# Will this change to a Trainium2 kernel pass its check?

The kernel runs 4 model parts in a row (deberta, fastc, griffin, zamba) on the 8 cores of one Trainium2 chip. It is written with Tile and Bass and kept as a source tree under src/, which a build step joins into one file. The check builds it, runs it in the instruction-level simulator with the race detector on, and compares the outputs with a reference. The source before the change passes.

## The change

~~~diff
--- a/src/griffin/plan.py
+++ b/src/griffin/plan.py
@@ -55,7 +55,7 @@
     "yt0": (59680, [P, 256], BF16),
     "yt1": (60192, [P, 256], BF16),
     "y0": (42656, [P, 2, P], BF16),
-    "y1": (13504, [P, 2, P], BF16),
+    "y1": (27648, [P, 2, P], BF16),
 }
 def loads(ins):
     w = lambda n: ins["griffin_w_" + n]
--- a/src/schedule.py
+++ b/src/schedule.py
@@ -125,16 +125,16 @@
         za_enter.run(g)
         for h, y in enumerate((r.y0, r.y1)):
             x.gather(h, y[:], "R p q d -> S p q R d")
-    tables.fetch(g, ACT.Exp)
     za_mix.run(g)
     za_close.residual(g)
     sp.dma_start(out=g.outs[2][:, :], in_=g.y_all[2][:, :, :].rearrange("t r d -> t (r d)"))
     flat = lambda t: t[:]
     with Exchange(g.tc, [z.all_sums2[:], z.outs0[:], z.outs1[:]]) as x:
-        za_close.squares(g)
-        x.gather(0, z.sums2[:], "R p q -> S p R q")
         for q, out in enumerate((z.out0, z.out1)):
             za_close.project(g, q)
+            if q == 0:
+                za_close.squares(g)
+                x.gather(0, z.sums2[:], "R p q -> S p R q")
             x.scatter(1 + q, out[:], "R p S c -> S p R c")
     za_close.root(g)
     y3 = [g.y_all[3][q * 128 : (q + 1) * 128, :, :] for q in range(2)]
--- a/src/zamba/close.py
+++ b/src/zamba/close.py
@@ -22,22 +22,23 @@
     nc, z = g.nc, g.zamba
     summed, moved, kept = g.sem.pe[0], g.sem.act[0], g.sem.dve[0]
     out, banks = ((z.out0, (0, 1, 2, 3)), (z.out1, (5, 6, 7, 4)))[q]
-    w = [stream.slot(g, W_O + i) for i in range(2)]
+    w, mg = [stream.slot(g, W_O + i) for i in range(2)], (z.mg0, z.mg1, z.mg2, z.mg3)
     done = {
-        (summed, 4): [z.mg[:], *(s[:] for s in w)],
+        (summed, 4): [*(t[:] for t in mg), *(s[:] for s in w)],
         (moved, 2): [out[:], *g.arena.held(banks[0], banks[2])],
         (kept, 2): [out[:], *g.arena.held(banks[1], banks[3])],
     }
     with g.tc.tile_critical(name=f"za_out{q}", done=done):
+        for h in range(HEADS):
+            for n in range(4):
+                at = h % 2 * D + n * 512
+                last = nc.tensor.matmul(g.arena.bank(banks[n]), lhsT=mg[h][:, q * 128 : (q + 1) * 128], rhs=w[h // 2][:, at : at + 512], start=h == 0, stop=h == HEADS - 1)
+                if h == HEADS - 1:
+                    last.then_inc(summed, 1)
         for n in range(4):
-            bank = g.arena.bank(banks[n])
-            for h in range(HEADS):
-                at = h % 2 * D + n * 512
-                last = nc.tensor.matmul(bank, lhsT=z.mg[:, h, q * 128 : (q + 1) * 128], rhs=w[h // 2][:, at : at + 512], start=h == 0, stop=h == HEADS - 1)
-            last.then_inc(summed, 1)
             engine, copy, sem = (nc.vector, nc.vector.tensor_copy, kept) if n % 2 else (nc.scalar, nc.scalar.copy, moved)
             engine.wait_ge(summed, n + 1)
-            copy(out[:, 2 * n : 2 * n + 2, :], bank.rearrange("p (s c) -> p s c", s=2)).then_inc(sem, 1)
+            copy(out[:, 2 * n : 2 * n + 2, :], g.arena.bank(banks[n]).rearrange("p (s c) -> p s c", s=2)).then_inc(sem, 1)
 def root(g):
     z = g.zamba
     added, rooted = g.sem.dve[0], g.sem.pool[0]
--- a/src/zamba/enter.py
+++ b/src/zamba/enter.py
@@ -1,5 +1,6 @@
 from concourse import mybir
 from src.common import clock, stream
+from src.zamba import links
 from src.zamba.config import BLOCKS, EPS, GET, HEADS, IN, K, PUT, T, TAPS
 from src.zamba.plan import U_COLS, W_U, W_Z
 ACT, ALU, AXIS = mybir.ActivationFunctionType, mybir.AluOpType, mybir.AxisListType
@@ -25,28 +26,34 @@
     pool.tensor_tensor(root, root, g.c.root[:].to_broadcast([128, 2]), ALU.pow).then_inc(rooted, 1)
 def run(g):
     nc, z, arena = g.nc, g.zamba, g.arena
-    made, swept, spread, timed = g.sem.pe[:4]
-    curved, softened = g.sem.act[:2]
-    added, scaled, stepped = g.sem.dve[:3]
+    made, swept, spreads, timed, linked, turned = g.sem.pe[:6]
+    curved, softened, faded = g.sem.act[:3]
+    added, scaled, stepped, masked, gapped, valued = g.sem.dve[:6]
     rooted = g.sem.pool[0]
     slots = [stream.slot(g, n) for n in (W_U, W_U + 1, W_Z, W_Z + 1)]
     done = {
         (made, 1 + BLOCKS + HEADS): [z.h[:], z.w_dt[:], *(s[:] for s in slots)],
         (swept, BLOCKS): [z.raw[:], z.taps[:]],
-        (spread, 1): [z.ones[:], g.c.ones[:]],
-        (curved, BLOCKS + 1): [z.u[:], z.gate[:], *arena.held(4, 5)],
+        (spreads, 3): [z.ones[:], g.c.ones[:], z.sel[:], z.dt[:]],
+        (curved, BLOCKS + 1): [z.u[:], z.gate[:]],
         (softened, 1): [z.rate[:]],
-        (added, 5): [z.all_sums[:], z.root[:], z.diag[:], g.c.eye32[:], *arena.held(6)],
+        (added, 5): [z.all_sums[:], z.root[:], z.diag[:]],
         (rooted, 1): [g.c.root[:]],
-        (scaled, 1 + BLOCKS + HEADS): [z.scale[:], z.gate[:], *arena.held(0, 2)],
+        (scaled, 1 + BLOCKS + HEADS): [z.scale[:], z.gate[:], *arena.held(0)],
         (timed, 1): [g.c.eye32[:]],
-        (stepped, 3): [z.step[:], z.one[:], z.dt[:], z.by[:], *arena.held(7)],
+        (stepped, 3): [z.step[:], z.one[:]],
+        (linked, 1): [],
+        (masked, 3): [z.link[:], z.tri[:], *arena.held(2)],
+        (gapped, 2 * HEADS): arena.held(6, 7),
+        (faded, HEADS): [z.fade[:]],
+        (turned, HEADS): [g.c.eye[:]],
+        (valued, 2 * HEADS): [z.v[:], z.by[:], *arena.held(4, 5)],
     }
     with g.tc.tile_critical(name="za_in", done=done):
         clock.keep(g, 7, 8)
         for n in range(4):
             make(g, n, slots, made, scaled)
-        scales(g, added, rooted, spread)
+        scales(g, added, rooted, spreads)
         take(g, 0, made, scaled)
         nc.scalar.wait_ge(scaled, 1)
         nc.scalar.activation(z.dt[:, 0, :], z.dt[:, 0, :], ACT.Softplus, bias=z.rate[:, 0:1]).then_inc(softened, 1)
@@ -58,6 +65,15 @@
                 make(g, n + 3, slots, made, scaled)
             if n == 3:
                 steps(g, softened, stepped, timed)
+            if n == 4:
+                links.links(g, curved, linked, masked)
+            if n == 5:
+                links.spread(g, stepped, spreads)
+            if 5 <= n < 5 + HEADS:
+                links.gaps(g, n - 5, spreads, gapped)
+            if n > BLOCKS:
+                links.values(g, n - 1 - BLOCKS, curved, turned, valued)
+                links.fade(g, n - 1 - BLOCKS, gapped, faded)
         nc.scalar.wait_ge(scaled, 1 + BLOCKS + HEADS)
         nc.scalar.activation(z.gate[:], z.gate[:], ACT.Silu).then_inc(curved, 1)
 def bank_of(g, n):
@@ -90,7 +106,7 @@
         out = z.gate[:, n - 1 - BLOCKS, :]
     dve.wait_ge(made, n + 1)
     dve.tensor_tensor(out, bank_of(g, n), scale, ALU.mult).then_inc(scaled, 1)
-def scales(g, added, rooted, spread):
+def scales(g, added, rooted, spreads):
     nc, z, bank = g.nc, g.zamba, g.arena.bank(6)[:, 0:T]
     root_of(g, z.all_sums[:], z.root[:], IN, EPS, added, rooted)
     nc.vector.wait_ge(rooted, 1)
@@ -99,8 +115,8 @@
     nc.tensor.wait_ge(added, 4)
     for q in range(2):
         last = nc.tensor.matmul(bank[:, q * 128 : (q + 1) * 128], lhsT=z.ones[:], rhs=z.diag[:, q, :], start=True, stop=True)
-    last.then_inc(spread, 1)
-    nc.vector.wait_ge(spread, 1)
+    last.then_inc(spreads, 1)
+    nc.vector.wait_ge(spreads, 1)
     nc.vector.tensor_copy(z.scale[:], bank).then_inc(added, 1)
     nc.vector.wait_ge(added, 5)
 def sweep(g, n, swept, scaled, curved):
--- /dev/null
+++ b/src/zamba/links.py
@@ -0,0 +1,45 @@
+from concourse import mybir
+from src.common.arena import BF16
+from src.zamba.config import GET, HEADS, PUT, T
+ACT, ALU = mybir.ActivationFunctionType, mybir.AluOpType
+def links(g, curved, linked, masked):
+    nc, z = g.nc, g.zamba
+    bank = g.arena.bank(3)[:, 0 : T + 128]
+    put, get = z.u[:, PUT, :], z.u[:, GET, :]
+    nc.tensor.wait_ge(curved, 2)
+    nc.tensor.matmul(bank[:, 0:T], lhsT=put[:, 0:128], rhs=get, start=True, stop=True)
+    nc.tensor.matmul(bank[:, T:], lhsT=put[:, 128:], rhs=get[:, 128:], start=True, stop=True).then_inc(linked, 1)
+    nc.vector.wait_ge(linked, 1)
+    for cols in (slice(0, 128), slice(T, T + 128)):
+        nc.vector.tensor_tensor(z.link[:, cols], bank[:, cols], z.tri[:], ALU.mult).then_inc(masked, 1)
+    nc.vector.tensor_copy(z.link[:, 128:T], bank[:, 128:T]).then_inc(masked, 1)
+def spread(g, stepped, spreads):
+    pe, z = g.nc.tensor, g.zamba
+    pe.wait_ge(stepped, 3)
+    for h in range(HEADS):
+        last = pe.matmul(g.arena.bank(6 + h // 2)[:, h % 2 * T : h % 2 * T + T], lhsT=z.sel[:, h, :], rhs=z.dt[:, 1, :], start=True, stop=True)
+        if h % 2:
+            last.then_inc(spreads, 1)
+def gaps(g, h, spreads, gapped):
+    dve, z = g.nc.vector, g.zamba
+    bank = g.arena.bank(6 + h // 2)[:, h % 2 * T : h % 2 * T + T]
+    dve.wait_ge(spreads, 2 + h // 2)
+    for q, (src, to) in enumerate(((bank, slice(0, T)), (bank[:, 128:], slice(T, T + 128)))):
+        dve.tensor_scalar(z.fade[:, h, to], src, z.by[:, 1, q, h : h + 1], 0.0, ALU.subtract, ALU.min).then_inc(gapped, 1)
+def fade(g, h, gapped, faded):
+    act, z = g.nc.scalar, g.zamba
+    act.wait_ge(gapped, 2 * h + 2)
+    act.activation(z.fade[:, h, :], z.fade[:, h, :], ACT.Exp).then_inc(faded, 1)
+def values(g, h, curved, turned, valued):
+    nc, z = g.nc, g.zamba
+    bank = g.arena.bank(4 + h % 2, BF16)[:, 0:T].rearrange("p (q e) -> p q e", q=2)
+    nc.tensor.wait_ge(curved, HEADS + 2)
+    if h >= 2:
+        nc.tensor.wait_ge(valued, 2 * (h - 1))
+    for q in range(2):
+        last = nc.tensor.transpose(bank[:, q, :], z.u[:, h, q * 128 : (q + 1) * 128], g.c.eye[:])
+    last.then_inc(turned, 1)
+    nc.vector.wait_ge(turned, h + 1)
+    for q in range(2):
+        nc.vector.tensor_scalar(z.v[:, h, q, :], bank[:, q, :], z.by[:, 0, q, h : h + 1], None, ALU.mult).then_inc(valued, 1)
+
--- a/src/zamba/mix.py
+++ b/src/zamba/mix.py
@@ -1,106 +1,54 @@
 from concourse import mybir
-from src.common.arena import BF16
-from src.zamba.config import GET, HEADS, PUT, T
+from src.zamba.config import HEADS, T
 from src.zamba.plan import G_O
 ACT, ALU = mybir.ActivationFunctionType, mybir.AluOpType
 def run(g):
-    nc, z, arena = g.nc, g.zamba, g.arena
-    linked, spread, turned, mixed = g.sem.pe[:4]
-    faded, squared, gained = g.sem.act[:3]
-    masked, gapped, weighed, valued, skipped = g.sem.dve[:5]
+    z, arena = g.zamba, g.arena
+    mixed = g.sem.pe[0]
+    squared, gained = g.sem.act[:2]
+    weighed, skipped = g.sem.dve[:2]
     gated = g.sem.pool[0]
     done = {
-        (linked, 1): [],
-        (masked, 3): [z.tri[:], *arena.held(3)],
-        (spread, HEADS): [z.sel[:], z.dt[:]],
-        (gapped, 2 * HEADS): arena.held(4, 5),
-        (faded, HEADS): [],
         (weighed, HEADS): [z.fade[:], z.link[:]],
-        (turned, HEADS): [z.u[:], g.c.eye[:]],
-        (valued, 2 * HEADS): [z.by[:], *arena.held(6)],
         (mixed, HEADS): [z.v[:], z.w[:]],
-        (skipped, HEADS): [z.u[:], z.skip[:], *arena.held(0)],
+        (skipped, HEADS): [z.u[:], z.skip[:], *arena.held(6, 7)],
         (gated, HEADS): [z.gate[:]],
         (squared, HEADS): [z.sq2[:]],
-        (gained, HEADS): [z.m[:], z.mg[:], z.cols[:]],
+        (gained, 1): [z.mg0[:]],
+        (gained, 2): [z.mg1[:]],
+        (gained, 3): [z.mg2[:]],
+        (gained, HEADS): [z.mg3[:], z.m[:], z.cols[:]],
     }
     with g.tc.tile_critical(name="za_mix", done=done):
-        gaps(g, 0, spread, weighed, gapped)
-        links(g, linked, masked)
-        for s in range(HEADS + 2):
+        for s in range(HEADS + 1):
             if s < HEADS:
-                if s:
-                    gaps(g, s, spread, weighed, gapped)
-                fade(g, s, gapped, faded)
-                values(g, s, turned, mixed, valued)
-            if 1 <= s <= HEADS:
-                weigh(g, s - 1, faded, masked, mixed, weighed)
-                mix(g, s - 1, weighed, valued, skipped, mixed)
-            if s >= 2:
-                finish(g, s - 2, mixed, skipped, gated, squared, gained)
-def links(g, linked, masked):
-    nc, z = g.nc, g.zamba
-    bank = g.arena.bank(3)[:, 0 : T + 128]
-    put, get = z.u[:, PUT, :], z.u[:, GET, :]
-    nc.tensor.matmul(bank[:, 0:T], lhsT=put[:, 0:128], rhs=get, start=True, stop=True)
-    nc.tensor.matmul(bank[:, T:], lhsT=put[:, 128:], rhs=get[:, 128:], start=True, stop=True).then_inc(linked, 1)
-    nc.vector.wait_ge(linked, 1)
-    for cols in (slice(0, 128), slice(T, T + 128)):
-        nc.vector.tensor_tensor(z.link[:, cols], bank[:, cols], z.tri[:], ALU.mult).then_inc(masked, 1)
-    nc.vector.tensor_copy(z.link[:, 128:T], bank[:, 128:T]).then_inc(masked, 1)
-def gaps(g, h, spread, weighed, gapped):
-    nc, z = g.nc, g.zamba
-    bank = g.arena.bank(4 + h % 2)[:, 0:T]
-    if h >= 2:
-        nc.tensor.wait_ge(gapped, 2 * (h - 1))
-    nc.tensor.matmul(bank, lhsT=z.sel[:, h, :], rhs=z.dt[:, 1, :], start=True, stop=True).then_inc(spread, 1)
-    nc.vector.wait_ge(spread, h + 1)
-    if h >= 2:
-        nc.vector.wait_ge(weighed, h - 1)
-    for q, (src, to) in enumerate(((bank, slice(0, T)), (bank[:, 128:], slice(T, T + 128)))):
-        nc.vector.tensor_scalar(z.fade[:, h % 2, to], src, z.by[:, 1, q, h : h + 1], 0.0, ALU.subtract, ALU.min).then_inc(gapped, 1)
-def fade(g, h, gapped, faded):
-    act, z = g.nc.scalar, g.zamba
-    act.wait_ge(gapped, 2 * h + 2)
-    act.activation(z.fade[:, h % 2, :], z.fade[:, h % 2, :], ACT.Exp).then_inc(faded, 1)
-def values(g, h, turned, mixed, valued):
-    nc, z = g.nc, g.zamba
-    bank = g.arena.bank(6, BF16)[:, 0:T].rearrange("p (q e) -> p q e", q=2)
-    if h:
-        nc.tensor.wait_ge(valued, 2 * h)
-    for q in range(2):
-        last = nc.tensor.transpose(bank[:, q, :], z.u[:, h, q * 128 : (q + 1) * 128], g.c.eye[:])
-    last.then_inc(turned, 1)
-    nc.vector.wait_ge(turned, h + 1)
-    if h >= 2:
-        nc.vector.wait_ge(mixed, h - 1)
-    for q in range(2):
-        nc.vector.tensor_scalar(z.v[:, h % 2, q, :], bank[:, q, :], z.by[:, 0, q, h : h + 1], None, ALU.mult).then_inc(valued, 1)
-def weigh(g, h, faded, masked, mixed, weighed):
+                weigh(g, s, mixed, weighed)
+                mix(g, s, weighed, skipped, mixed)
+            if s:
+                finish(g, s - 1, mixed, skipped, gated, squared, gained)
+def weigh(g, h, mixed, weighed):
     dve, z = g.nc.vector, g.zamba
-    dve.wait_ge(faded, h + 1)
-    dve.wait_ge(masked, 3)
     if h >= 2:
         dve.wait_ge(mixed, h - 1)
-    dve.tensor_tensor(z.w[:, h % 2, :], z.fade[:, h % 2, :], z.link[:], ALU.mult).then_inc(weighed, 1)
-def mix(g, h, weighed, valued, skipped, mixed):
+    dve.tensor_tensor(z.w[:, h % 2, :], z.fade[:, h, :], z.link[:], ALU.mult).then_inc(weighed, 1)
+def mix(g, h, weighed, skipped, mixed):
     pe, z = g.nc.tensor, g.zamba
-    bank = g.arena.bank(h % 2)[:, 0:T]
+    bank = g.arena.bank(6 + h % 2)[:, 0:T]
     pe.wait_ge(weighed, h + 1)
-    pe.wait_ge(valued, 2 * h + 2)
     if h >= 2:
         pe.wait_ge(skipped, h - 1)
-    pe.matmul(bank, lhsT=z.v[:, h % 2, 0, :], rhs=z.w[:, h % 2, 0:T], start=True, stop=False)
-    pe.matmul(bank[:, 128:], lhsT=z.v[:, h % 2, 1, :], rhs=z.w[:, h % 2, T:], start=False, stop=True).then_inc(mixed, 1)
+    pe.matmul(bank, lhsT=z.v[:, h, 0, :], rhs=z.w[:, h % 2, 0:T], start=True, stop=False)
+    pe.matmul(bank[:, 128:], lhsT=z.v[:, h, 1, :], rhs=z.w[:, h % 2, T:], start=False, stop=True).then_inc(mixed, 1)
 def finish(g, h, mixed, skipped, gated, squared, gained):
     nc, z, m = g.nc, g.zamba, g.zamba.m[:, h % 2, :]
     nc.vector.wait_ge(mixed, h + 1)
     if h >= 2:
-        nc.vector.wait_ge(gained, h - 1)
-    nc.vector.scalar_tensor_tensor(m, z.u[:, h, :], z.skip[:, h : h + 1], g.arena.bank(h % 2)[:, 0:T], ALU.mult, ALU.add).then_inc(skipped, 1)
+        nc.vector.wait_ge(squared, h - 1)
+    nc.vector.scalar_tensor_tensor(m, z.u[:, h, :], z.skip[:, h : h + 1], g.arena.bank(6 + h % 2)[:, 0:T], ALU.mult, ALU.add).then_inc(skipped, 1)
     nc.gpsimd.wait_ge(skipped, h + 1)
     nc.gpsimd.tensor_tensor(m, m, z.gate[:, h, :], ALU.mult).then_inc(gated, 1)
     nc.scalar.wait_ge(gated, h + 1)
+    out = (z.mg0, z.mg1, z.mg2, z.mg3)[h]
+    nc.scalar.activation(out[:], m, ACT.Copy, scale=z.cols[:, G_O + h : G_O + h + 1]).then_inc(gained, 1)
     nc.scalar.activation(z.sq2[:, h, :], m, ACT.Square).then_inc(squared, 1)
-    nc.scalar.activation(z.mg[:, h, :], m, ACT.Copy, scale=z.cols[:, G_O + h : G_O + h + 1]).then_inc(gained, 1)
 
--- a/src/zamba/plan.py
+++ b/src/zamba/plan.py
@@ -33,12 +33,15 @@
     "step": (5248, [HEADS, T], F32),
     "by": (6272, [P, 2, 2, HEADS], F32),
     "link": (6336, [P, T + 128], F32),
-    "fade": (7872, [P, 2, T + 128], F32),
-    "w": (10944, [P, 2, T + 128], BF16),
-    "v": (12480, [P, 2, 2, P], BF16),
+    "fade": (7872, [P, HEADS, T + 128], F32),
+    "w": (14016, [P, 2, T + 128], BF16),
+    "v": (15552, [P, HEADS, 2, P], BF16),
     "m": (18944, [P, 2, T], F32),
     "sq2": (20992, [P, HEADS, T], BF16),
-    "mg": (23040, [P, HEADS, T], BF16),
+    "mg0": (23040, [P, T], BF16),
+    "mg1": (23552, [P, T], BF16),
+    "mg2": (24064, [P, T], BF16),
+    "mg3": (24576, [P, T], BF16),
     "x": (25088, [P, 2, COLS], BF16),
     "y0": (26112, [P, COLS], BF16),
     "y1": (26624, [P, COLS], BF16),
~~~

## Review

The diff moves za_close.squares between the two projections, removes a table fetch before za_mix.run, and moves tile y1 in the griffin plan. This look reads src/schedule.py: in what order do the stages run, and where does y1 live?

~~~text
$ cat -n src/schedule.py | sed -n '1,80p'
1	from concourse import mybir
2	from src.common import stream, tables
3	from src.common.arena import BF16, WORK, recut
4	from src.common.exchange import Exchange
5	from src.deberta import attend as de_attend, ffn as de_ffn, load as de_load, mix as de_mix, plan as de_plan, project as de_project
6	from src.deberta.config import HALO, OWN, ROWS
7	from src.fastc import attend as fc_attend, close as fc_close, conv as fc_conv, half as fc_half, load as fc_load, plan as fc_plan, project as fc_project
8	from src.griffin import enter as gr_enter, load as gr_load, mlp as gr_mlp, plan as gr_plan, recur as gr_recur, rows as gr_rows
9	from src.griffin.config import CHUNKS, MAIN, TAIL_AT
10	from src.zamba import close as za_close, enter as za_enter, load as za_load, mix as za_mix, plan as za_plan
11	ACT = mybir.ActivationFunctionType
12	def place(g):
13	    g.loads = de_plan.loads(g.ins) | fc_plan.loads(g.ins) | gr_plan.loads(g.ins) | za_plan.loads(g.ins, g.c.pid)
14	    shift = lambda plan, by: {n: (at + by, *rest) for n, (at, *rest) in plan.items()}
15	    fc_at = max(de_plan.END, za_plan.END)
16	    gr_at = fc_at + fc_plan.END
17	    work = gr_at + gr_plan.END
18	    lay = lambda name, consts, at, plan: g.arena.lay(name, shift(consts, at) | shift(plan, work), WORK)
19	    g.deberta = lay("de", de_plan.CONSTS, 0, de_plan.WORK)
20	    g.fastc = lay("fc", fc_plan.CONSTS, fc_at, fc_plan.WORK)
21	    g.griffin = lay("gr", gr_plan.CONSTS, gr_at, gr_plan.WORK)
22	    g.zamba = lay("za", za_plan.CONSTS, 0, za_plan.WORK)
23	    dram = lambda name, shape: g.nc.dram_tensor(name, shape, BF16)
24	    g.y_all = [dram("y0_all", [8, OWN, 768]), dram("y1_all", [8, OWN, 512]), dram("y2_all", [512, 8, 128]), dram("y3_all", [256, 8, 256])]
25	def run(g):
26	    place(g)
27	    de_load.slots(g)
28	    de_load.run(g)
29	    fc_load.clear(g)
30	    gr_load.clear(g)
31	    fc_load.run(g)
32	    gr_load.run(g)
33	    deberta(g)
34	    fastc(g)
35	    griffin(g)
36	    zamba(g)
37	def deberta(g):
38	    d = g.deberta
39	    de_project.run(g)
40	    with Exchange(g.tc, [d.mixr[:]]) as x:
41	        de_attend.run(g)
42	        x.scatter(0, recut(d.mixt[:, 0:ROWS], [d.mixt[:].ap[0], [OWN, 8], [1, ROWS]]), "R p S a -> S p R a")
43	    tables.fetch(g, ACT.Gelu_apprx_tanh)
44	    de_mix.run(g)
45	    stream.feed(g, 5, 11, 1)
46	    fc_load.prepare(g)
47	    de_ffn.run(g)
48	    stream.feed(g, 12, 14)
49	    tables.fetch(g, ACT.Silu)
50	def fastc(g):
51	    d, f = g.deberta, g.fastc
52	    fc_half.run(g, 1)
53	    tables.fetch(g, ACT.Exp)
54	    za_load.run(g)
55	    with Exchange(g.tc, [f.kts[:], f.vs[0:OWN, :, :]]) as x:
56	        fc_project.keys(g)
57	        x.gather(0, f.own[:].rearrange("p k t -> p (k t)"), "R p f -> S p R f")
58	        x.gather(1, f.v[HALO : HALO + OWN, :], "R p f -> S p R f")
59	    fc_project.queries(g)
60	    with Exchange(g.tc, [g.y_all[0][:, :, :]]) as x:
61	        fc_attend.run(g)
62	        x.gather(0, d.y[HALO : HALO + OWN, :], "R p f -> S R p f")
63	    stream.feed(g, 15, 23, 2)
64	    tables.fetch(g, ACT.Sigmoid)
65	    fc_conv.run(g)
66	    stream.feed(g, 24, 25)
67	    fc_half.run(g, 2)
68	    stream.feed(g, 26, 26)
69	def griffin(g):
70	    f, r, sp = g.fastc, g.griffin, g.nc.sync
71	    for t in (r.u, r.tail_u):
72	        g.nc.gpsimd.memset(t[:, 0:3], 0.0)
73	    with Exchange(g.tc, [r.h[:]]) as x:
74	        fc_close.run(g)
75	        gr_enter.scale(g)
76	        x.gather(0, r.own[:].rearrange("p k t -> p (k t)"), "R p f -> S p R f")
77	    gr_load.prepare(g)
78	    tables.fetch(g, ACT.Gelu_apprx_tanh)
79	    lanes = (slice(0, 96), slice(96, 128))
80	    with Exchange(g.tc, [*(r.us[at, :, :] for at in lanes), g.y_all[1][:, :, :]]) as x:
~~~

Lines 15 to 22 place every WORK plan at the same base work, so griffin and zamba WORK tiles overlap in bytes, and lines 35 to 36 run griffin before zamba. y1 is a griffin tile gathered in the diff's hunk around za_enter. This look asks: what are the remaining steps, and which zamba stages run while y0 and y1 are still being written and gathered?

~~~text
$ cat -n src/schedule.py | sed -n '80,150p'
80	    with Exchange(g.tc, [*(r.us[at, :, :] for at in lanes), g.y_all[1][:, :, :]]) as x:
81	        gr_enter.run(g)
82	        for i, u in enumerate((r.uc[0:MAIN, :], r.tail_uc[TAIL_AT, :])):
83	            view = r.us[lanes[i], :, :].rearrange_multi_partition("(r q) k t -> r q k t", r=8)
84	            x.gather(i, u.rearrange_multi_partition("(q k) t -> q k t", k=CHUNKS), "R q k t -> S R q k t", view)
85	        x.gather(2, f.y[HALO : HALO + OWN, :], "R p f -> S R p f")
86	    stream.feed(g, 27, 28, 3)
87	    tables.fetch(g, ACT.Exp)
88	    za_load.prepare(g)
89	    za_load.join(g, 25)
90	    za_load.join(g, 26)
91	    gr_rows.residual(g)
92	    with Exchange(g.tc, [r.mixr[at, :, :] for at in lanes]) as x:
93	        gr_recur.run(g)
94	        for i, mix in enumerate((r.mix[0:MAIN, :], r.tail_mix[TAIL_AT, :])):
95	            view = r.mixr[lanes[i], :, :].rearrange_multi_partition("(r q) k a -> r q k a", r=8)
96	            x.scatter(i, mix.rearrange_multi_partition("(q k) (s a) -> q k s a", k=CHUNKS, s=8), "R q k S a -> S R q k a", view)
97	    za_load.join(g, 27)
98	    with Exchange(g.tc, [r.hs2[:], r.xts[:]]) as x:
99	        gr_rows.run(g)
100	        x.gather(0, r.ht[:].rearrange("p k t -> p (k t)"), "R p f -> S p R f")
101	        x.scatter(1, r.xt[:], "R p S a -> S p R a")
102	    tables.fetch(g, ACT.Gelu_apprx_tanh)
103	    za_load.join(g, 28)
104	    with Exchange(g.tc, [r.parts0[:]]) as x:
105	        gr_mlp.run(g, 0)
106	        x.scatter(0, r.part0[:], "R p S t -> S p R t")
107	    stream.feed(g, 29, 30, 4)
108	def zamba(g):
109	    r, z, sp = g.griffin, g.zamba, g.nc.sync
110	    g.nc.gpsimd.memset(z.raw[:, :, 0:3], 0.0)
111	    with Exchange(g.tc, [r.parts1[:], z.h[:], z.all_sums[:]]) as x:
112	        gr_mlp.run(g, 1)
113	        x.scatter(0, r.part1[:], "R p S t -> S p R t")
114	        tables.fetch(g, ACT.Softplus)
115	        gr_mlp.add_up(g, 0)
116	        x.gather(1, r.yt0[:], "R p t -> S p R t")
117	        za_enter.squares(g, r.yt0)
118	        x.gather(2, z.sums[:], "R p q -> S p R q")
119	    gr_mlp.add_up(g, 1)
120	    stream.hold(g, 5)
121	    for i in range(2):
122	        sp.dma_start(out=g.outs[i][:, :], in_=g.y_all[i][:, :, :].rearrange("r p f -> (r p) f"))
123	    y2 = g.y_all[2][:, :, :].rearrange("(h q p) r d -> h p q r d", h=2, p=128)
124	    with Exchange(g.tc, [y2[0], y2[1]]) as x:
125	        za_enter.run(g)
126	        for h, y in enumerate((r.y0, r.y1)):
127	            x.gather(h, y[:], "R p q d -> S p q R d")
128	    tables.fetch(g, ACT.Exp)
129	    za_mix.run(g)
130	    za_close.residual(g)
131	    sp.dma_start(out=g.outs[2][:, :], in_=g.y_all[2][:, :, :].rearrange("t r d -> t (r d)"))
132	    flat = lambda t: t[:]
133	    with Exchange(g.tc, [z.all_sums2[:], z.outs0[:], z.outs1[:]]) as x:
134	        za_close.squares(g)
135	        x.gather(0, z.sums2[:], "R p q -> S p R q")
136	        for q, out in enumerate((z.out0, z.out1)):
137	            za_close.project(g, q)
138	            x.scatter(1 + q, out[:], "R p S c -> S p R c")
139	    za_close.root(g)
140	    y3 = [g.y_all[3][q * 128 : (q + 1) * 128, :, :] for q in range(2)]
141	    with Exchange(g.tc, y3) as x:
142	        for q, y in enumerate((z.y0, z.y1)):
143	            za_close.finish(g, q)
144	            x.gather(q, y[:], "R p c -> S p R c")
145	    for q in range(2):
146	        sp.dma_start(out=g.outs[3][q * 128 : (q + 1) * 128, :], in_=y3[q].rearrange("t r d -> t (r d)"))
~~~

The diff moves y1 in src/griffin/plan.py from 13504 to 27648. This look asks: which griffin tiles have offsets and sizes that meet the new range of y1, and is it in the WORK table?

~~~text
$ cat -n src/griffin/plan.py | sed -n '1,75p'
1	from src.common.arena import BF16, F32, P
2	from src.common.stream import rows
3	from src.griffin.config import CHUNKS, D, IN, KD, KF, KI, OWN, SIDE_BY_SIDE, T, TAIL, TAPS
4	B_Y, B_U, B_R, B_I, RATE, TAP = 0, 1, 2, 3, 4, 5
5	TAIL_COLS, RATE0 = 9, 18
6	G_M = 19
7	NCOLS = 27
8	W_IN, W_GATE, W_O, W_MLP, W_DOWN = 19, 20, 21, 23, 24
9	CONSTS = {
10	    "rows": (0, [P, P], BF16),
11	    "cols": (256, [P, NCOLS], F32),
12	    "half": (384, [P, 2], F32),
13	    "decay": (416, [P, 3], F32),
14	    "gain": (448, [P, 2, KI], BF16),
15	    "flat": (480, [P, 2 * SIDE_BY_SIDE + D], BF16),
16	    "taps": (2944, [P, TAPS, P], BF16),
17	    "tail_taps": (3968, [SIDE_BY_SIDE, TAPS, TAIL], BF16),
18	    "w_in_tail": (4288, [P, KI, SIDE_BY_SIDE], BF16),
19	    "w_gate_tail": (5120, [P, CHUNKS, SIDE_BY_SIDE], BF16),
20	}
21	END = 7200
22	WORK = {
23	    "hs": (0, [104, IN], BF16),
24	    "own": (1024, [P, KI, 96], BF16),
25	    "ss": (1792, [104, 4], F32),
26	    "x": (1856, [OWN, IN], BF16),
27	    "mixr": (2880, [P, CHUNKS, OWN], BF16),
28	    "sq2": (4160, [OWN, 2, IN], F32),
29	    "xh": (8256, [OWN, 2, D], BF16),
30	    "ht": (12352, [P, KD, OWN], BF16),
31	    "xt": (13376, [P, KD, OWN], BF16),
32	    "h": (14848, [P, 8, KI * 96], BF16),
33	    "act": (14848, [P, 2, 256], BF16),
34	    "hid0": (15872, [P, KF, 256], BF16),
35	    "hid1": (17408, [P, KF, 256], BF16),
36	    "us": (20992, [P, CHUNKS, T], BF16),
37	    "hs2": (20992, [P, 8, KD * OWN], BF16),
38	    "side": (31232, [P, T], BF16),
39	    "tail_side": (32256, [SIDE_BY_SIDE, T], BF16),
40	    "u": (33280, [P, 3 + T], BF16),
41	    "tail_u": (34336, [SIDE_BY_SIDE, 3 + T], BF16),
42	    "uc": (35392, [P, T], BF16),
43	    "tail_uc": (36416, [SIDE_BY_SIDE, T], BF16),
44	    "mix": (37440, [P, T], BF16),
45	    "tail_mix": (38464, [SIDE_BY_SIDE, T], BF16),
46	    "th": (39488, [SIDE_BY_SIDE, 2, 256], F32),
47	    "xts": (41632, [P, 8, OWN], BF16),
48	    "keep": (43296, [P, 2, T], F32),
49	    "gate": (47392, [P, 2, T], F32),
50	    "feed": (51488, [P, 2, T], F32),
51	    "part0": (43296, [P, KD, 256], BF16),
52	    "part1": (47392, [P, KD, 256], BF16),
53	    "parts0": (51488, [P, 8, 256], BF16),
54	    "parts1": (55584, [P, 8, 256], BF16),
55	    "yt0": (59680, [P, 256], BF16),
56	    "yt1": (60192, [P, 256], BF16),
57	    "y0": (42656, [P, 2, P], BF16),
58	    "y1": (13504, [P, 2, P], BF16),
59	}
60	def loads(ins):
61	    w = lambda n: ins["griffin_w_" + n]
62	    out = {W_IN: [], W_GATE: []}
63	    for i, n in enumerate("yu"):
64	        halves = w(n)[:, :].rearrange("(h p k) n -> h p (k n)", h=2, p=P)
65	        out[W_IN] += [((2 * i + h) * KI * 160, halves[h]) for h in range(2)]
66	    for i, n in enumerate("ri"):
67	        out[W_GATE] += by_chunks(w(n), 160, 0, CHUNKS, i * CHUNKS * 160)
68	    for h in range(2):
69	        out[W_O + h] = by_chunks(w("o"), D, 5 * h, 5, 0)
70	    out[W_MLP] = [(i * 8 * 384, rows(w("m" + n), 0, 8)) for i, n in enumerate(("gate", "up"))]
71	    out[W_DOWN] = [(0, rows(w("mdown"), 0, KF))]
72	    return out
73	def by_chunks(matrix, n, first, count, at):
74	    m = matrix[:, :].rearrange("(c q k) n -> c q (k n)", c=8, k=CHUNKS)[:, :, first * n : (first + count) * n]
75	    return [(at, m[:, 0:12, :], 0), (at, m[:, 12:16, :], 96)]
~~~

The diff enlarges fade and v, shifts w, and splits mg into four tiles in src/zamba/plan.py. This look asks: what are the offsets of all zamba tiles, and does one meet y0 or y1 of griffin?

~~~text
$ cat -n src/zamba/plan.py | sed -n '1,75p'
1	import concourse.bass as bass
2	from src.common.arena import BF16, F32, P
3	from src.common.stream import rows
4	from src.zamba.config import BLOCKS, COLS, HEADS, K, T, TAPS, V
5	G_A, G_O, TAP = 0, 16, 20
6	U_COLS = 1024
7	NCOLS = TAP + TAPS * BLOCKS
8	W_Z, W_U, W_O = 25, 27, 29
9	NEXT = 31
10	CONSTS = {
11	    "rows": (0, [64, P], BF16),
12	    "cols": (256, [P, NCOLS], F32),
13	    "skip": (448, [P, HEADS], BF16),
14	    "head": (480, [HEADS, 2], BF16),
15	    "rate": (512, [HEADS, 2], F32),
16	    "raw_dt": (544, [P, 2 * K, HEADS], BF16),
17	    "w_dt": (672, [P, K, HEADS], BF16),
18	    "tri": (736, [P, P], F32),
19	    "ones": (1248, [P, P], F32),
20	    "sel": (1760, [HEADS, HEADS, P], F32),
21	    "one": (3808, [HEADS, T], F32),
22	    "taps": (4832, [P, BLOCKS, TAPS, P], BF16),
23	}
24	END = 10976
25	WORK = {
26	    "scale": (0, [P, T], F32),
27	    "sq": (1024, [P, T], F32),
28	    "sums": (2048, [P, 2], F32),
29	    "all_sums": (2080, [P, 8, 2], F32),
30	    "root": (2144, [P, 2], F32),
31	    "diag": (2176, [P, 2, P], F32),
32	    "dt": (3200, [HEADS, 2, T], F32),
33	    "step": (5248, [HEADS, T], F32),
34	    "by": (6272, [P, 2, 2, HEADS], F32),
35	    "link": (6336, [P, T + 128], F32),
36	    "fade": (7872, [P, 2, T + 128], F32),
37	    "w": (10944, [P, 2, T + 128], BF16),
38	    "v": (12480, [P, 2, 2, P], BF16),
39	    "m": (18944, [P, 2, T], F32),
40	    "sq2": (20992, [P, HEADS, T], BF16),
41	    "mg": (23040, [P, HEADS, T], BF16),
42	    "x": (25088, [P, 2, COLS], BF16),
43	    "y0": (26112, [P, COLS], BF16),
44	    "y1": (26624, [P, COLS], BF16),
45	    "sums2": (27136, [P, 2], F32),
46	    "all_sums2": (27168, [P, 8, 2], F32),
47	    "root2": (27232, [P, 2], F32),
48	    "h": (29184, [P, 8, T], BF16),
49	    "raw": (33280, [P, BLOCKS, 3 + T], BF16),
50	    "u": (36416, [P, BLOCKS, T], BF16),
51	    "gate": (39488, [P, HEADS, T], BF16),
52	    "out0": (43296, [P, 8, COLS], BF16),
53	    "out1": (47392, [P, 8, COLS], BF16),
54	    "outs0": (51488, [P, 8, COLS], BF16),
55	    "outs1": (55584, [P, 8, COLS], BF16),
56	}
57	def loads(ins, pid):
58	    w = lambda n: ins["zamba_w_" + n]
59	    out = {}
60	    for h in range(2):
61	        out[W_Z + h] = [(i * 4 * 512, rows(w("z"), i * K + 4 * h, i * K + 4 * h + 4)) for i in range(2)]
62	        out[W_U + h] = []
63	        for i in range(2):
64	            part = rows(w("u"), i * K + 4 * h, i * K + 4 * h + 4)
65	            first = i * 4 * U_COLS
66	            out[W_U + h] += [(first, part[:, :, bass.ds(pid * 512, 512)], 0, U_COLS), (first + 512, part[:, :, V:], 0, U_COLS)]
67	        out[W_O + h] = [(0, rows(w("o"), 2 * h, 2 * h + 2))]
68	    return out
~~~

The plans show griffin hs2 and us starting at 20992, below the new y1 range that starts at 27648, while zamba h starts at 29184. The enlarged v now ends at 17600 and reaches griffin hid0 and hid1; fade ends at 14016 and the shifted w at 15552, below both. The plans are placed through arena.lay, and the sections name banks through arena.held and arena.bank. This look asks: how are lay and bank written?

~~~text
$ grep -rnE . src/common/arena.py
1:from types import SimpleNamespace
2:from concourse import bass, mybir
3:BF16 = mybir.dt.bfloat16
4:F32 = mybir.dt.float32
5:SIZE = {BF16: 2, F32: 4}
6:P = 128
7:CONSTS = (16512, 16512 + 5632)
8:WEIGHTS = (CONSTS[1], CONSTS[1] + 9 * 12288)
9:WORK = (WEIGHTS[1], 229344)
10:class Arena:
11:    def __init__(self, nc):
12:        self.nc, self.at, self.first, self.placed = nc, {}, {}, {}
13:        self.slab = nc.alloc_sbuf_tensor("slab", [P, (WORK[1] - CONSTS[0]) // 4], F32)
14:        self.pairs = [nc.alloc_psum_tensor(f"pair{i}", [P, 1024], F32) for i in range(2)]
15:        self.singles = [nc.alloc_psum_tensor(f"bank{i}", [P, 512], F32) for i in range(4, 8)]
16:    def place(self, region, name, shape, dtype=BF16):
17:        at = self.at.setdefault(region, region[0])
18:        self.at[region] = at + -(-nbytes(shape, dtype) // 32) * 32
19:        self.first[name] = at
20:        assert self.at[region] <= region[1], f"{name}: region ends at {region[1]}, needs {self.at[region]}"
21:        return self.put(name, shape, dtype, at)
22:    def put(self, name, shape, dtype, at):
23:        tensor = self.nc.alloc_sbuf_tensor_at(name, list(shape), dtype, offset=at)
24:        self.placed[tensor.name] = tensor
25:        return tensor
26:    def over(self, old, name, shape, dtype=BF16):
27:        return self.nc.alloc_sbuf_tensor_at(name, list(shape), dtype, offset=self.first[old])
28:    def restart(self, region, at=None):
29:        self.at[region] = region[0] if at is None else at
30:    def lay(self, layer, plan, region):
31:        out = SimpleNamespace()
32:        for name, (at, shape, dtype) in plan.items():
33:            assert at % 32 == 0 and region[0] + at + nbytes(shape, dtype) <= region[1], f"{layer} {name}: {at} + {nbytes(shape, dtype)}"
34:            setattr(out, name, self.put(f"{layer}_{name}", shape, dtype, region[0] + at))
35:        return out
36:    def bank(self, i, dtype=F32):
37:        ap = self.pairs[i // 2][:, i % 2 * 512 : i % 2 * 512 + 512] if i < 4 else self.singles[i - 4][:]
38:        return ap if dtype == F32 else ap.bitcast(dtype)
39:    def pair(self, i, width):
40:        return self.pairs[i][:].rearrange("p (b n) -> p b n", b=2)[:, :, 0:width]
(51 lines in all)
~~~

The schedule calls gr_mlp.run and gr_mlp.add_up before za_enter.run, and these are the likely users of hid0, hid1, act, hs2, y0 and y1. This look asks: who reads and writes these tiles in src/griffin/mlp.py, and on which banks and semaphores?

~~~text
$ cat -n src/griffin/mlp.py | sed -n '1,80p'
1	from concourse import mybir
2	from src.common import clock, stream
3	from src.common.arena import BF16
4	from src.griffin.config import D, HALF, KD, KF, OWN
5	from src.griffin.plan import W_DOWN, W_MLP
6	ACT, ALU = mybir.ActivationFunctionType, mybir.AluOpType
7	def run(g, h):
8	    nc, r, arena = g.nc, g.griffin, g.arena
9	    made, summed = g.sem.pe[:2]
10	    bent, moved = g.sem.act[:2]
11	    met, kept = g.sem.dve[:2]
12	    w_mlp, w_down = stream.slot(g, W_MLP), stream.slot(g, W_DOWN)
13	    hid, part = ((r.hid0, r.part0), (r.hid1, r.part1))[h]
14	    done = {
15	        (made, 2 * KF): [r.hs2[:], w_mlp[:], *([g.c.ones[:]] if h == 0 else [])],
16	        (bent, KF): [],
17	        (met, KF): [r.act[:], *arena.held(0, 2)],
18	        (summed, KD): [hid[:], w_down[:]],
19	        (moved, KD // 2): [part[:], *arena.held(4, 6)],
20	        (kept, KD // 2): [part[:], *arena.held(5, 7)],
21	    }
22	    with g.tc.tile_critical(name=f"gr_mlp{h}", done=done):
23	        if h == 0:
24	            clock.keep(g, 4, 28)
25	        for f in range(KF):
26	            widen(g, h, f, made, met)
27	            nc.scalar.wait_ge(made, 2 * f + 1)
28	            if f >= 2:
29	                nc.scalar.wait_ge(met, f - 1)
30	            nc.scalar.activation(r.act[:, f % 2, :], arena.bank(f % 2 * 2)[:, 0:HALF], ACT.Gelu_apprx_tanh).then_inc(bent, 1)
31	            nc.vector.wait_ge(made, 2 * f + 2)
32	            nc.vector.wait_ge(bent, f + 1)
33	            nc.vector.tensor_tensor(hid[:, f, :], r.act[:, f % 2, :], arena.bank(f % 2 * 2 + 1)[:, 0:HALF], ALU.mult).then_inc(met, 1)
34	        for j in range(KD):
35	            narrow(g, h, j, met, moved, kept, summed)
36	def widen(g, h, f, made, met):
37	    pe, r, w = g.nc.tensor, g.griffin, stream.slot(g, W_MLP)
38	    if f >= 2:
39	        pe.wait_ge(met, f - 1)
40	    for i in range(2):
41	        out = g.arena.bank(f % 2 * 2 + i)[:, 0:HALF]
42	        for k in range(KD):
43	            at = (i * KD + k) * 384 + f * 128
44	            last = pe.matmul(out, lhsT=w[:, at : at + 128], rhs=r.hs2[:, 4 * h : 4 * h + 4, k * OWN : (k + 1) * OWN], start=k == 0, stop=k == KD - 1)
45	            if h == f == i == k == 0:
46	                stream.arrived(g, last)
47	        last.then_inc(made, 1)
48	def narrow(g, h, j, met, moved, kept, summed):
49	    nc, r, w = g.nc, g.griffin, stream.slot(g, W_DOWN)
50	    hid, part = ((r.hid0, r.part0), (r.hid1, r.part1))[h]
51	    out = g.arena.bank(4 + j % 4)[:, 0:HALF]
52	    engine, copy, sem = (nc.vector, nc.vector.tensor_copy, kept) if j % 2 else (nc.scalar, nc.scalar.copy, moved)
53	    if j >= 4:
54	        nc.tensor.wait_ge(sem, (j - 4) // 2 + 1)
55	    for f in range(KF):
56	        if j == 0:
57	            nc.tensor.wait_ge(met, f + 1)
58	        last = nc.tensor.matmul(out, lhsT=w[:, f * D + j * 128 : f * D + j * 128 + 128], rhs=hid[:, f, :], start=f == 0, stop=f == KF - 1)
59	        if h == 1 and j == f == 0:
60	            stream.free(g, W_MLP, last)
61	    last.then_inc(summed, 1)
62	    engine.wait_ge(summed, j + 1)
63	    copy(part[:, j, :], out).then_inc(sem, 1)
64	def add_up(g, h):
65	    nc, r, arena = g.nc, g.griffin, g.arena
66	    summed, turned = g.sem.pe[:2]
67	    filed, written = g.sem.act[:2]
68	    total, bank = arena.bank(0)[:, 0:HALF], arena.bank(2, BF16)[:, 0:HALF].rearrange("p (q d) -> p q d", q=2)
69	    parts, yt, y = ((r.parts0, r.yt0, r.y0), (r.parts1, r.yt1, r.y1))[h]
70	    done = {
71	        (summed, 1): [parts[:], r.xts[:]],
72	        (filed, 1): [yt[:], *arena.held(0)],
73	        (turned, 1): [yt[:], g.c.eye[:]],
74	        (written, 1): [y[:], *arena.held(2)],
75	    }
76	    with g.tc.tile_critical(name=f"gr_sum{h}", done=done):
77	        first = nc.tensor.matmul(total, lhsT=g.c.eye[:], rhs=r.xts[:, 4 * h : 4 * h + 4, :], start=True, stop=False)
78	        if h == 1:
79	            stream.free(g, W_DOWN, first)
80	        for c in range(8):
~~~

The diff interleaves links, gaps, values and fade in za_enter.run. This look asks: in the unchanged file, in which order do make, take, sweep and steps run?

~~~text
$ cat -n src/zamba/enter.py | sed -n '1,80p'
1	from concourse import mybir
2	from src.common import clock, stream
3	from src.zamba.config import BLOCKS, EPS, GET, HEADS, IN, K, PUT, T, TAPS
4	from src.zamba.plan import U_COLS, W_U, W_Z
5	ACT, ALU, AXIS = mybir.ActivationFunctionType, mybir.AluOpType, mybir.AxisListType
6	ORDER = (PUT, GET, 0, 1, 2, 3)
7	def squares(g, yt):
8	    nc, z, bank = g.nc, g.zamba, g.arena.bank(4)[:, 0:2]
9	    squared, summed, filed = g.sem.act[0], g.sem.pe[0], g.sem.dve[0]
10	    done = {(squared, 1): [yt[:]], (summed, 1): [z.sq[:], z.ones[:]], (filed, 1): [z.sums[:], *g.arena.held(4)]}
11	    with g.tc.tile_critical(name="za_squares", done=done):
12	        nc.scalar.activation(z.sq[:], yt[:], ACT.Square).then_inc(squared, 1)
13	        nc.tensor.wait_ge(squared, 1)
14	        for q in range(2):
15	            last = nc.tensor.matmul(bank[:, q : q + 1], lhsT=z.sq[:, q * 128 : (q + 1) * 128], rhs=z.ones[:, 0:1], start=True, stop=True)
16	        last.then_inc(summed, 1)
17	        nc.vector.wait_ge(summed, 1)
18	        nc.vector.tensor_copy(z.sums[:], bank).then_inc(filed, 1)
19	def root_of(g, sums, root, width, eps, added, rooted):
20	    dve, pool = g.nc.vector, g.nc.gpsimd
21	    dve.tensor_reduce(root, sums.rearrange("p r q -> p q r"), AXIS.X, ALU.add).then_inc(added, 1)
22	    dve.wait_ge(added, 1)
23	    dve.tensor_scalar(root, root, 1.0 / width, eps, ALU.mult, ALU.add).then_inc(added, 1)
24	    pool.wait_ge(added, 2)
25	    pool.tensor_tensor(root, root, g.c.root[:].to_broadcast([128, 2]), ALU.pow).then_inc(rooted, 1)
26	def run(g):
27	    nc, z, arena = g.nc, g.zamba, g.arena
28	    made, swept, spread, timed = g.sem.pe[:4]
29	    curved, softened = g.sem.act[:2]
30	    added, scaled, stepped = g.sem.dve[:3]
31	    rooted = g.sem.pool[0]
32	    slots = [stream.slot(g, n) for n in (W_U, W_U + 1, W_Z, W_Z + 1)]
33	    done = {
34	        (made, 1 + BLOCKS + HEADS): [z.h[:], z.w_dt[:], *(s[:] for s in slots)],
35	        (swept, BLOCKS): [z.raw[:], z.taps[:]],
36	        (spread, 1): [z.ones[:], g.c.ones[:]],
37	        (curved, BLOCKS + 1): [z.u[:], z.gate[:], *arena.held(4, 5)],
38	        (softened, 1): [z.rate[:]],
39	        (added, 5): [z.all_sums[:], z.root[:], z.diag[:], g.c.eye32[:], *arena.held(6)],
40	        (rooted, 1): [g.c.root[:]],
41	        (scaled, 1 + BLOCKS + HEADS): [z.scale[:], z.gate[:], *arena.held(0, 2)],
42	        (timed, 1): [g.c.eye32[:]],
43	        (stepped, 3): [z.step[:], z.one[:], z.dt[:], z.by[:], *arena.held(7)],
44	    }
45	    with g.tc.tile_critical(name="za_in", done=done):
46	        clock.keep(g, 7, 8)
47	        for n in range(4):
48	            make(g, n, slots, made, scaled)
49	        scales(g, added, rooted, spread)
50	        take(g, 0, made, scaled)
51	        nc.scalar.wait_ge(scaled, 1)
52	        nc.scalar.activation(z.dt[:, 0, :], z.dt[:, 0, :], ACT.Softplus, bias=z.rate[:, 0:1]).then_inc(softened, 1)
53	        for n in range(1, 1 + BLOCKS + HEADS):
54	            take(g, n, made, scaled)
55	            if n <= BLOCKS:
56	                sweep(g, n - 1, swept, scaled, curved)
57	            if n + 3 <= BLOCKS + HEADS:
58	                make(g, n + 3, slots, made, scaled)
59	            if n == 3:
60	                steps(g, softened, stepped, timed)
61	        nc.scalar.wait_ge(scaled, 1 + BLOCKS + HEADS)
62	        nc.scalar.activation(z.gate[:], z.gate[:], ACT.Silu).then_inc(curved, 1)
63	def bank_of(g, n):
64	    return g.arena.bank((n - 1) % 3)[:, 0:T] if n else g.arena.bank(3)[0:HEADS, 0:T]
65	def make(g, n, slots, made, scaled):
66	    pe, z = g.nc.tensor, g.zamba
67	    if n >= 4:
68	        pe.wait_ge(scaled, n - 2)
69	    for k in range(K):
70	        if n == 0:
71	            w = z.w_dt[:, k, :]
72	        elif n <= BLOCKS:
73	            at = k % 4 * U_COLS + ORDER[n - 1] * 128
74	            w = slots[k // 4][:, at : at + 128]
75	        else:
76	            at = k % 4 * 512 + (n - 1 - BLOCKS) * 128
77	            w = slots[2 + k // 4][:, at : at + 128]
78	        last = pe.matmul(bank_of(g, n), lhsT=w, rhs=z.h[:, k, :], start=k == 0, stop=k == K - 1)
79	        if n == k == 0:
80	            stream.arrived(g, last)
~~~

The same file holds sweep and steps beyond the hunk, where banks and the curved semaphore are decided. This look asks: what do scales, sweep and steps do with banks 4 to 7 and which tile do they fill at what count?

~~~text
$ cat -n src/zamba/enter.py | sed -n '81,150p'
81	    last.then_inc(made, 1)
82	def take(g, n, made, scaled):
83	    dve, z = g.nc.vector, g.zamba
84	    scale = z.scale[:] if n else z.scale[0:HEADS, :]
85	    if n == 0:
86	        out = z.dt[:, 0, :]
87	    elif n <= BLOCKS:
88	        out = z.raw[:, ORDER[n - 1], 3:]
89	    else:
90	        out = z.gate[:, n - 1 - BLOCKS, :]
91	    dve.wait_ge(made, n + 1)
92	    dve.tensor_tensor(out, bank_of(g, n), scale, ALU.mult).then_inc(scaled, 1)
93	def scales(g, added, rooted, spread):
94	    nc, z, bank = g.nc, g.zamba, g.arena.bank(6)[:, 0:T]
95	    root_of(g, z.all_sums[:], z.root[:], IN, EPS, added, rooted)
96	    nc.vector.wait_ge(rooted, 1)
97	    for q in range(2):
98	        nc.vector.tensor_scalar(z.diag[:, q, :], g.c.eye32[:], z.root[:, q : q + 1], None, ALU.mult).then_inc(added, 1)
99	    nc.tensor.wait_ge(added, 4)
100	    for q in range(2):
101	        last = nc.tensor.matmul(bank[:, q * 128 : (q + 1) * 128], lhsT=z.ones[:], rhs=z.diag[:, q, :], start=True, stop=True)
102	    last.then_inc(spread, 1)
103	    nc.vector.wait_ge(spread, 1)
104	    nc.vector.tensor_copy(z.scale[:], bank).then_inc(added, 1)
105	    nc.vector.wait_ge(added, 5)
106	def sweep(g, n, swept, scaled, curved):
107	    nc, z, b = g.nc, g.zamba, ORDER[n]
108	    out = g.arena.bank(4 + n % 2)[:, 0:T]
109	    nc.tensor.wait_ge(scaled, n + 2)
110	    if n >= 2:
111	        nc.tensor.wait_ge(curved, n - 1)
112	    for j in range(TAPS):
113	        last = nc.tensor.matmul(out, lhsT=z.taps[:, b, j, :], rhs=z.raw[:, b, j : j + T], start=j == 0, stop=j == TAPS - 1)
114	    last.then_inc(swept, 1)
115	    nc.scalar.wait_ge(swept, n + 1)
116	    nc.scalar.activation(z.u[:, b, :], out, ACT.Silu).then_inc(curved, 1)
117	def steps(g, softened, stepped, timed):
118	    nc, z, bank = g.nc, g.zamba, g.arena.bank(7)
119	    nc.vector.wait_ge(softened, 1)
120	    nc.vector.tensor_scalar(z.step[:], z.dt[:, 0, :], z.rate[:, 1:2], None, ALU.mult).then_inc(stepped, 1)
121	    nc.vector.wait_ge(stepped, 1)
122	    nc.vector.tensor_tensor_scan(z.dt[:, 1, :], z.one[:], z.step[:], 0.0, ALU.mult, ALU.add).then_inc(stepped, 1)
123	    nc.tensor.wait_ge(stepped, 2)
124	    for i in range(2):
125	        for q in range(2):
126	            at = (i * 2 + q) * HEADS
127	            last = nc.tensor.transpose(bank[:, at : at + HEADS], z.dt[:, i, q * 128 : (q + 1) * 128], g.c.eye32[0:HEADS, 0:HEADS])
128	    last.then_inc(timed, 1)
129	    nc.vector.wait_ge(timed, 1)
130	    nc.vector.tensor_copy(z.by[:].rearrange("p i q h -> p (i q h)"), bank[:, 0 : 4 * HEADS]).then_inc(stepped, 1)
~~~

The enter lines show curved 2 covering PUT and GET, curved 6 covering all blocks before the transposes on banks 4 and 5, and bank 6 read before any scaled increment. The diff releases pair 1 (banks 2 and 3) at masked 3 although bank 2 serves takes 6 and 9. This look asks: which tiles and banks do residual, squares, project and root use in src/zamba/close.py?

~~~text
$ cat -n src/zamba/close.py | sed -n '1,80p'
1	from concourse import bass, mybir
2	from src.common import stream
3	from src.zamba.config import COLS, D, EPS, HEADS, T, V
4	from src.zamba.enter import root_of
5	from src.zamba.plan import W_O
6	ACT, ALU = mybir.ActivationFunctionType, mybir.AluOpType
7	def residual(g):
8	    y2 = g.y_all[2][0:T, :, :].rearrange("(q p) r d -> p q (r d)", p=128)
9	    g.nc.sync.dma_start(out=g.zamba.x[:], in_=y2[:, :, bass.ds(g.c.pid % 4 * COLS, COLS)])
10	def squares(g):
11	    nc, z, bank = g.nc, g.zamba, g.arena.bank(4)[:, 0:2]
12	    summed, filed = g.sem.pe[0], g.sem.dve[0]
13	    done = {(summed, 1): [z.sq2[:], g.c.ones[:]], (filed, 1): [z.sums2[:], *g.arena.held(4)]}
14	    with g.tc.tile_critical(name="za_squares2", done=done):
15	        for q in range(2):
16	            for h in range(HEADS):
17	                last = nc.tensor.matmul(bank[:, q : q + 1], lhsT=z.sq2[:, h, q * 128 : (q + 1) * 128], rhs=g.c.ones[:, 0:1], start=h == 0, stop=h == HEADS - 1)
18	        last.then_inc(summed, 1)
19	        nc.vector.wait_ge(summed, 1)
20	        nc.vector.tensor_copy(z.sums2[:], bank).then_inc(filed, 1)
21	def project(g, q):
22	    nc, z = g.nc, g.zamba
23	    summed, moved, kept = g.sem.pe[0], g.sem.act[0], g.sem.dve[0]
24	    out, banks = ((z.out0, (0, 1, 2, 3)), (z.out1, (5, 6, 7, 4)))[q]
25	    w = [stream.slot(g, W_O + i) for i in range(2)]
26	    done = {
27	        (summed, 4): [z.mg[:], *(s[:] for s in w)],
28	        (moved, 2): [out[:], *g.arena.held(banks[0], banks[2])],
29	        (kept, 2): [out[:], *g.arena.held(banks[1], banks[3])],
30	    }
31	    with g.tc.tile_critical(name=f"za_out{q}", done=done):
32	        for n in range(4):
33	            bank = g.arena.bank(banks[n])
34	            for h in range(HEADS):
35	                at = h % 2 * D + n * 512
36	                last = nc.tensor.matmul(bank, lhsT=z.mg[:, h, q * 128 : (q + 1) * 128], rhs=w[h // 2][:, at : at + 512], start=h == 0, stop=h == HEADS - 1)
37	            last.then_inc(summed, 1)
38	            engine, copy, sem = (nc.vector, nc.vector.tensor_copy, kept) if n % 2 else (nc.scalar, nc.scalar.copy, moved)
39	            engine.wait_ge(summed, n + 1)
40	            copy(out[:, 2 * n : 2 * n + 2, :], bank.rearrange("p (s c) -> p s c", s=2)).then_inc(sem, 1)
41	def root(g):
42	    z = g.zamba
43	    added, rooted = g.sem.dve[0], g.sem.pool[0]
44	    done = {(added, 2): [z.all_sums2[:]], (rooted, 1): [z.root2[:], g.c.root[:]]}
45	    with g.tc.tile_critical(name="za_root2", done=done):
46	        root_of(g, z.all_sums2[:], z.root2[:], V, EPS, added, rooted)
47	def finish(g, q):
48	    nc, z = g.nc, g.zamba
49	    summed, closed = g.sem.pe[0], g.sem.dve[0]
50	    outs, y = ((z.outs0, z.y0), (z.outs1, z.y1))[q]
51	    total = g.arena.bank(2 * q)[:, 0:COLS]
52	    done = {(summed, 1): [outs[:], g.c.eye[:]], (closed, 1): [y[:], z.x[:], z.root2[:], *g.arena.held(2 * q)]}
53	    with g.tc.tile_critical(name=f"za_finish{q}", done=done):
54	        for c in range(8):
55	            last = nc.tensor.matmul(total, lhsT=g.c.eye[:], rhs=outs[:, c, :], start=c == 0, stop=c == 7)
56	        last.then_inc(summed, 1)
57	        nc.vector.wait_ge(summed, 1)
58	        nc.vector.scalar_tensor_tensor(y[:], total, z.root2[:, q : q + 1], z.x[:, q, :], ALU.mult, ALU.add).then_inc(closed, 1)
~~~

The arena lines gave addresses but ended before held, and the diff takes six pe, three act and six dve semaphores in za_in. This look asks: where are the semaphores of each engine list defined, and what does held do?

~~~text
$ grep -rnE 'def held|return .*pairs|\bsem = |sem\.(pe|act|dve|pool)\b *=|alloc_semaphore|SimpleNamespace\(|clear_sem|sem_clear|Semaphore|for (_|i|n|name) in range\([4-9]\)' src
src/main.py:22:    g = SimpleNamespace(nc=nc, tc=tc, ins=ins, outs=outs, arena=arena)
src/main.py:23:    g.sem = Sems(tc)
src/griffin/mlp.py:52:    engine, copy, sem = (nc.vector, nc.vector.tensor_copy, kept) if j % 2 else (nc.scalar, nc.scalar.copy, moved)
src/deberta/project.py:27:        for i in range(6):
src/common/arena.py:31:        out = SimpleNamespace()
src/common/arena.py:40:        return self.pairs[i][:].rearrange("p (b n) -> p b n", b=2)[:, :, 0:width]
src/common/arena.py:43:    def held(self, *banks):
src/common/arena.py:44:        return [self.pairs[b // 2][:] if b < 4 else self.singles[b - 4][:] for b in banks]
src/common/stream.py:15:    return SimpleNamespace(
src/common/stream.py:17:        landed=[tc.alloc_semaphore(f"landed{i}") for i in range(TURNS)],
src/common/stream.py:18:        freed=[tc.alloc_semaphore(f"freed{i}") for i in range(TURNS)],
src/common/stream.py:19:        calm=tc.alloc_semaphore("calm"),
src/common/stream.py:29:    sem = g.sem.small[0]
src/common/ffn.py:8:        for i in range(4):
src/common/sems.py:7:            setattr(self, engine, [tc.alloc_semaphore(f"{engine}{i}") for i in range(count)])
src/common/sems.py:8:        self.small = [tc.alloc_semaphore(f"small{i}") for i in range(9)]
src/common/sems.py:9:        self.norm = SimpleNamespace(**{name: tc.alloc_semaphore(name) for name in NORM})
src/zamba/close.py:32:        for n in range(4):
src/zamba/close.py:38:            engine, copy, sem = (nc.vector, nc.vector.tensor_copy, kept) if n % 2 else (nc.scalar, nc.scalar.copy, moved)
src/zamba/enter.py:47:        for n in range(4):
~~~

The close lines show squares on bank 4, project 0 on banks 0 to 3, and pe0, act0 and dve0 shared with za_mix. The earlier grep named src/common/sems.py but not the counts or the clearing. This look asks: what numbers does src/common/sems.py hold per engine, and are six for pe and dve available?

~~~text
$ grep -rnE . src/common/sems.py
1:from types import SimpleNamespace
2:COUNTS = {"pe": 6, "act": 5, "dve": 7, "pool": 4}
3:NORM = {"tallied": "dve", "rooted": "pool", "shifted": "dve", "centred_d": "dve", "centred_a": "act", "flipped": "pe", "fed_d": "dve", "fed_a": "act"}
4:class Sems:
5:    def __init__(self, tc):
6:        for engine, count in COUNTS.items():
7:            setattr(self, engine, [tc.alloc_semaphore(f"{engine}{i}") for i in range(count)])
8:        self.small = [tc.alloc_semaphore(f"small{i}") for i in range(9)]
9:        self.norm = SimpleNamespace(**{name: tc.alloc_semaphore(name) for name in NORM})
~~~

The close lines did not show when the tile slots in done become free, and mg0 to mg3 now have different release counts. This look asks: what do the documents state about tile_critical, its done mapping and semaphore reuse?

~~~text
$ grep -rnE 'tile_critical|done=|done\b.*(sem|count|release)|critical.*(clear|wait|semaphore|engine)' docs
(library or docs, not printed)
~~~

The counts are 6 pe, 5 act and 7 dve, enough for the 6, 3 and 6 taken in za_in. The documents showed that done values count from section entry, so sections may share a semaphore; no line of the section entry code or of src/common/exchange.py was read. The hazards named are shared bytes, banks 2 and 4 to 7, lost waits, early releases and the moved squares. Does the changed kernel pass?

## Verdict

1. The change moves links, gaps, fades and values into za_in, enlarges fade and v, splits mg, moves y1 and delays squares.
2. Bytes: fade takes 7872 + 4*384*4 = 14016, w starts there, and v ends at 15552 + 2048 = 17600, below m. Fade would meet the old y1 at 13504. The new y1 ends at 27648 + 512 = 28160, between root2 and h (29184). It overlaps hs2, which gr_mlp1 reads before gr_sum1 writes y1; both sections list their tile.
3. Banks: links wait curved 2, and make 7 has waited scaled 5, past the bank 3 read. Spread waits stepped 3, past the reads of banks 6 and 7. Values wait curved 6, past the sweeps on banks 4 and 5, then valued for reuse.
4. Lost waits: fade, link and v now cross a section under faded 4, masked 3 and valued 8. In mix, squared h-1 follows gained on the same engine.
5. Early releases: pair 1 at masked 3 precedes take 9, but project 0 needs mg, hence the gate after scaled 11. The m tile is released before its last Square; no later zamba WORK tile shares its bytes.
6. Engine order: each wait traced is met by earlier instructions, so no cycle appears. Squares on bank 4 stand before project 1.
7. Weightiest is step 5, closed by the gate chain. Section entry and Exchange internals stay open, likely harmless.

Forecast: passes.

## The check

~~~text
tile_stack_deberta_fastc_griffin_zamba.py: 42 modules, 2255 lines
Relative error of output 0 in the simulator: 3.128e-03
Relative error of output 1 in the simulator: 4.646e-03
Relative error of output 2 in the simulator: 7.461e-03
Relative error of output 3 in the simulator: 8.662e-03
1 passed
~~~

## What the pass rests on

The check passed, with largest error 8.662e-03. The placement of griffin y1 seems to carry most: in src/schedule.py its gather stands after za_enter.run, and za_in now fills all four heads of fade. Head 3 covers 7872 + 3*1536 = 12480 to 14016, which contains 13504 to 14016. With y1 back at 13504, does the check report a bad read, and of which tile?

Moving y1 to 27648 keeps its 512 bytes away from fade. The tile y1 is written in gr_sum1, and its gather is traced after the section za_in, which now writes fade. At 13504 the last 128 columns of head 3 of fade lie exactly on y1, so gaps and the Exp overwrite it before the gather reads. The read of y1 for y2_all should then find bytes last written through za_fade.

~~~diff
--- a/src/griffin/plan.py
+++ b/src/griffin/plan.py
@@ -55,7 +55,7 @@
     "yt0": (59680, [P, 256], BF16),
     "yt1": (60192, [P, 256], BF16),
     "y0": (42656, [P, 2, P], BF16),
-    "y1": (27648, [P, 2, P], BF16),
+    "y1": (13504, [P, 2, P], BF16),
 }
 def loads(ins):
     w = lambda n: ins["griffin_w_" + n]
~~~

A bad read is likely: the kernel should build and the simulator should stop at the gather of y1, with a "potentially conflicting with" message naming gr_y1 and za_fade; likely no race detector message and no deadlock.

~~~text
tile_stack_deberta_fastc_griffin_zamba.py: 42 modules, 2255 lines
E   concourse.bass_interp.WorkerFailure: Worker process crashed during simulation: 1 (exit code 1), 5 (exit code 1), 8 (exit code 1)
E   Worker 1 raised RuntimeError: Attempt to read data for sbuf tensor timed_kernel/gr_y1_263 (id: 154) accessed memory that's potentially conflicting with
E     - timed_kernel/za_fade_286 (debug: Some(OpDebugInfo(OpDebugInfoData { op_name: None, tensorizer_id: None, filename: Some("tile_stack_deberta_fastc_griffin_zamba.py"), lineno: Some(26), bass_funcname: Some("common_arena__Arena.put"), kernel_name: Some("test_tile_stack_deberta_fastc_griffin_zamba:timed_kernel"), 
E    [len(self.mem_ids) = 199]
E   caused by RuntimeError: in instruction I-3777: OpDebugInfo(OpDebugInfoData { op_name: None, tensorizer_id: None, filename: Some("tile_stack_deberta_fastc_griffin_zamba.py"), lineno: Some(126), bass_funcname: Some("common_exchange__Exchange._send"), kernel_name: Some("test_tile_stack_deberta_fastc_griffin_zamba:timed_kernel"), 
E   (The other workers' errors are in this exception's `raised`, and on stderr.)
1 failed
~~~

## Why

In src/schedule.py the gather of griffin y1 is traced after za_enter.run. The changed za_in section fills fade for all four heads, and head 3 covers WORK offsets 12480 to 14016. The old y1 range, 13504 to 14016, lies inside it; src/griffin/plan.py now places y1 at 27648 to 28160, between zamba root2 and h. The changed kernel passed. With only y1 put back at 13504, worker 1 stopped in Exchange._send on a read of gr_y1 "potentially conflicting with" za_fade. The runs isolate this placement, but not the bank waits, the early releases in done or the later squares.

In these runs, the gather of y1 held where no zamba WORK tile shared its bytes, and failed where fade, written between add_up and that gather, lay over them.

Read before the verdict: src/schedule.py:1-80, src/schedule.py:80-150, src/griffin/plan.py:1-75, src/zamba/plan.py:1-75, src/griffin/mlp.py:1-80, src/zamba/enter.py:1-80, src/zamba/enter.py:81-150, src/zamba/close.py:1-80.
